# Will this change to a Trainium2 kernel pass its check?

The kernel runs 3 model parts in a row (unet, mamba780, pythia1b) on the 8 cores of one Trainium2 chip. It is written with Tile and Bass and kept as a source tree under src/, which a build step joins into one file. The check builds it, runs it in the instruction-level simulator with the race detector on, and compares the outputs with a reference. The source before the change passes.

## The change

~~~diff
--- a/src/mamba/config.py
+++ b/src/mamba/config.py
@@ -11,5 +11,5 @@
 }
 GA, TV, TP, PARAM_ROWS = 0, 12, 24, 32
 ORDER = (2, 0, 1)
-PG, Z, DT, U, WO, END = 32, 38, 44, 50, 56, 57
+PG, Z, DT, U, WO, END = 32, 38, 44, 51, 57, 58
 
--- a/src/mamba/weights.py
+++ b/src/mamba/weights.py
@@ -1,6 +1,6 @@
 from concourse import bass
 from src.common import stream
-from src.mamba.config import GA, PG, TP, TV
+from src.mamba.config import GA, PG, TP, TV, U
 def by_tiles(dst, src):
     head = src[0:1280].rearrange("(r x) c -> r x c", x=160)
     yield dst[:, 0:8], head[:, 0:128].rearrange("r x c -> x r c")
@@ -9,16 +9,19 @@
     yield dst[:, 10], src[1280:1408]
     yield dst[0:96, 11], src[1440:1536]
     yield dst[96:128, 11], src[1408:1440]
-def run(kit):
+def inputs(kit):
     m, ins, core = kit.m, kit.ins, kit.core["sync"]
-    u, at = ins["mamba780_w_u"], PG
+    at = PG
     for dst, src in (
-        (m["mpg"], u[:, 3072:3328]),
+        (m["mpg"], ins["mamba780_w_u"][:, 3072:3328]),
         (m["mz"][:, :, 0:384], ins["mamba780_w_z"]),
         (m["mz"][:, :, 384:390], ins["mamba780_w_dt"][:, bass.ds(core * 6, 6)]),
-        (m["mu"], u[:, bass.ds(core * 384, 384)]),
     ):
         at = stream.issue(kit, at, by_tiles(dst, src))
+    return at
+def rest(kit):
+    m, ins, core = kit.m, kit.ins, kit.core["sync"]
+    at = stream.issue(kit, U, by_tiles(m["mu"], ins["mamba780_w_u"][:, bass.ds(core * 384, 384)]))
     wo = ins["mamba780_w_o"].rearrange("(r p k) c -> p r (k c)", p=128, k=3)
     return stream.issue(kit, at, [(m["mwo"].rearrange("p (r k) c -> p r (k c)", k=3), wo)])
 PARAM_LOADS = 6 + 2 + 4
--- a/src/pythia/config.py
+++ b/src/pythia/config.py
@@ -17,5 +17,5 @@
 }
 PARAMS = (("g_a", 16), ("b_a", 16), ("g_m", 16), ("b_m", 16), ("b_o", 16), ("b_down", 16), ("b_up", 8))
 GA, BA, GM, BM, BO, BD, BU = 0, 16, 32, 48, 64, 80, 96
-K, V, QKV, UP, OUT, DOWN, END = 57, 58, 59, 62, 66, 67, 71
+K, V, QKV, UP, OUT, DOWN, END = 50, 58, 59, 62, 66, 67, 71
 
--- a/src/schedule.py
+++ b/src/schedule.py
@@ -19,9 +19,10 @@
     weights.projections(kit, "kq")
     stream.hold(kit, recv[2], 112)
     weights.projections(kit, "v")
-    at = mamba_weights.run(kit)
+    at = mamba_weights.inputs(kit)
+    pythia_weights.cache(kit, "pK", at)
     stream.hold(kit, recv[4], 16)
-    pythia_weights.cache(kit, "pK", at)
+    mamba_weights.rest(kit)
     stream.hold(kit, recv[5], 48)
     pythia_weights.cache(kit, "pV", V)
     pythia_weights.first(kit)
--- a/src/unet/conv.py
+++ b/src/unet/conv.py
@@ -9,18 +9,21 @@
 def bias(kit, out, row, cols, width, **flags):
     ones = kit.m["ones"][0 : row.shape[0], 0:1].to_broadcast([row.shape[0], width])
     return kit.nc.tensor.matmul(out, row[:, cols], ones, **flags)
-def part(kit, w, row, ps, lo, hi, tiles, residual, silu=None):
+def part(kit, w, row, ps, lo, hi, tiles, residual, silu=None, load=None):
     nc, m, s = kit.nc, kit.m, kit.s
     if tiles[0] == 0:
-        if silu is not None:
+        if load is not None:
             nc.tensor.wait_ge(s.act, silu + 1)
         bias(kit, ps, row, slice(0, 128), hi - lo, start=True, stop=False)
-    for t in tiles:
-        if silu is not None:
-            nc.tensor.wait_ge(s.act, silu + share.chunk(t))
-        for j, slot in enumerate(taps(t)):
-            stop = t == 9 and j == 2 and not residual
-            mm = nc.tensor.matmul(ps, w[:, slot, 0:128], m["hp"][:, t, 1 + lo + j : 1 + hi + j], start=False, stop=stop)
+    order = [(t, j) for t in tiles for j in range(3)] if load is None else [(t, j) for j in range(3) for t in tiles]
+    for t, j in order:
+        if load is not None:
+            if j == 0:
+                nc.tensor.wait_ge(s.act, silu + share.chunk(t))
+            if t == 0:
+                nc.tensor.wait_ge(s.ring[(load + 2 * j) % 8], 16 * ((load + 2 * j) // 8 + 1))
+        stop = (t, j) == (9, 2) and not residual
+        mm = nc.tensor.matmul(ps, w[:, taps(t)[j], 0:128], m["hp"][:, t, 1 + lo + j : 1 + hi + j], start=False, stop=stop)
     if residual and tiles[-1] == 9:
         for b in range(lo // 128, (hi + 127) // 128):
             a, z = max(lo, 128 * b), min(hi, 128 * b + 128)
@@ -50,9 +53,9 @@
     banks = [kit.ps[i] for i in BANKS[rnd - 1]]
     p0, p1, rem = banks[0][:, 0:cut], banks[2][:, 0 : 512 - cut], banks[3][0:32]
     pe.wait_ge(s.par[1], 112)
-    for i in range(6):
+    part(kit, w, row, p0, 0, cut, range(10), residual, n.act - 8, load).then_inc(s.pe)
+    for i in (1, 3, 5):
         pe.wait_ge(s.ring[(load + i) % 8], 16 * ((load + i) // 8 + 1))
-    part(kit, w, row, p0, 0, cut, range(10), residual, n.act - 8).then_inc(s.pe)
     rest(kit, w, banks[1], n.act - 4)
     part(kit, w, row, p1, cut, 512, range(4), residual)
     pe.wait_ge(s.dve, n.dve + 3)
--- a/src/unet/weights.py
+++ b/src/unet/weights.py
@@ -24,10 +24,10 @@
         loads.append((dst[:, 24 + 2 * j : 26 + 2 * j], rows[:, 128:160].rearrange("r (k t) c -> r k (t c)", t=2)))
     loads = [(d.rearrange("p t c -> p (t c)"), s) for d, s in loads]
     if at == C1:
-        at = stream.issue(kit, at, loads[:2])
+        at = stream.issue(kit, at, loads[:4])
         biases(kit)
         stream.hold(kit, kit.s.recv[0], 32)
-        loads = loads[2:]
+        loads = loads[4:]
     return stream.issue(kit, at, loads)
 def convs(kit):
     begin(kit)
~~~

## Review

The change reorders ring loads in src/schedule.py, renumbers slots in two config files and splits the conv waits by tap in src/unet/conv.py. In which order are the ring loads issued, and where do the holds stand between them in src/schedule.py?

~~~text
$ cat -n src/schedule.py | sed -n '1,80p'
1	from src.common import consts, pe, stream
2	from src.common.kit import N
3	from src.mamba import block, handover, out, prenorm, proj
4	from src.mamba import plan as mamba_plan
5	from src.mamba import weights as mamba_weights
6	from src.pythia import block as pythia_block
7	from src.pythia import cache, norm
8	from src.pythia import plan as pythia_plan
9	from src.pythia import weights as pythia_weights
10	from src.pythia.config import END, OUT, V
11	from src.unet import attn, conv, intake, output, weights
12	from src.unet import plan as unet_plan
13	GRANTS = 8
14	ROWS = [*consts.ROWS, *unet_plan.ROWS, *mamba_plan.ROWS, *pythia_plan.ROWS]
15	def early_loads(kit):
16	    recv = kit.s.recv
17	    weights.convs(kit)
18	    stream.hold(kit, recv[2], 64)
19	    weights.projections(kit, "kq")
20	    stream.hold(kit, recv[2], 112)
21	    weights.projections(kit, "v")
22	    at = mamba_weights.run(kit)
23	    stream.hold(kit, recv[4], 16)
24	    pythia_weights.cache(kit, "pK", at)
25	    stream.hold(kit, recv[5], 48)
26	    pythia_weights.cache(kit, "pV", V)
27	    pythia_weights.first(kit)
28	def unet(kit, n):
29	    n = consts.build(kit, n)
30	    early_loads(kit)
31	    n = intake.run(kit, n)
32	    n = conv.first(kit, n, mamba_weights.params)
33	    n = conv.second(kit, n, pythia_weights.parameters)
34	    n = attn.run(kit, n)
35	    pe.warm(kit, 2, 16)
36	    n = output.run(kit, n)
37	    return cache.turn(kit, n, range(6), (2, 6))
38	def settle(kit, n):
39	    g, s = kit.nc.gpsimd, kit.s
40	    for lane, count in ((5, 64), (6, 64), (7, 16)):
41	        g.wait_ge(s.recv[lane], count)
42	        g.sem_inc(s.rows, 1)
43	    g.wait_ge(s.recv[0], 128)
44	    g.wait_ge(s.sent, n.sent)
45	    g.wait_ge(s.gone, 16 * GRANTS)
46	    for i in range(8):
47	        g.wait_ge(s.ring[i], 16 * ((END - 1 - i) // 8 + 1))
48	    g.sem_inc(s.settled, 1)
49	def run(kit):
50	    s, m, done = kit.s, kit.m, {}
51	    with kit.tc.tile_critical(name="all", done=done):
52	        n = unet(kit, N())
53	        turned = n.pe
54	        n = norm.setup(kit, n, 4)
55	        n = prenorm.setup(kit, n)
56	        pe.warm(kit, 1, 12)
57	        n = block.project(kit, n)
58	        stream.hold(kit, s.pe, turned)
59	        at = pythia_weights.rest(kit, "pwo", OUT)
60	        at = pythia_weights.rest(kit, "pdB", at)
61	        for name, group in (("pdA", 8), ("pdC", 17)):
62	            stream.hold(kit, s.pe, n.pe - proj.PE_END + group)
63	            at = pythia_weights.rest(kit, name, at)
64	        n = block.scan(kit, n)
65	        values = n.pool - 5
66	        rows = n
67	        n, qkv = pythia_block.project(kit, n)
68	        stream.hold(kit, s.pe, qkv.pe)
69	        pythia_weights.rest(kit, "pdD", at)
70	        n = pythia_block.attend(kit, n, qkv, values)
71	        settle(kit, n)
72	        done[s.act, rows.act] = [m["y0n"]]
73	        done[s.pool, rows.pool] = [m["y0n"]]
74	        done[s.act, n.act] = done[s.dve, n.dve] = [m["orow"]]
75	        done[s.pool, n.pool] = []
76	        for i, b in enumerate((2, 0, 1)):
77	            done[s.rows, i + 1] = [m[f"Z{b}"]]
78	        done[s.settled, 1] = [ap for name, ap in m.items() if name not in ("y0n", "orow", "Z0", "Z1", "Z2")] + kit.ps
79	    handover.store(kit)
80	    for b in (2, 0, 1):
~~~

Which semaphore does the issue function in src/common/stream.py increment for each load number, and what does the hold function wait for?

~~~text
$ cat -n src/common/stream.py | sed -n '1,13p'
1	from src.common.kit import RING
2	def hold(kit, sem, value):
3	    kit.nc.sync.wait_ge(sem, value)
4	def issue(kit, first, loads, engine=None):
5	    q, ring = engine or kit.nc.sync, kit.s.ring
6	    loads = list(loads)
7	    for i, (dst, src) in enumerate(loads, first):
8	        if i >= RING:
9	            q.wait_ge(ring[i % RING], 16 * (i // RING))
10	        q.dma_start(out=dst, in_=src).then_inc(ring[i % RING], 16)
11	    return first + len(loads)
12	def rows(tensor):
13	    return tensor.rearrange("(t p) c -> p t c", p=128)
~~~

In src/schedule.py the sync hold on recv[4] stood before the pK load and the Mamba loads stood before that hold; stream.issue waits on ring[i % RING] only. For the Mamba tiles, what rows, widths and starts does src/mamba/plan.py set for mu, mwo, mz and mpg?

~~~text
$ cat -n src/mamba/plan.py | sed -n '1,62p'
1	from src.common.arena import BF16, F32, M_OUT, M_PRE, M_PROJ, M_SSD, P_AT, P_END, U_IN, U_O
2	D = 168064
3	S = 5120
4	V = 69824
5	C = 209312
6	ROWS = [
7	    ("mz", 51200, (128, 12, 392), BF16, U_IN, M_PROJ),
8	    ("mu", 60608, (128, 12, 384), BF16, U_IN, M_PROJ),
9	    ("mpg", V, (128, 12, 256), BF16, U_IN, M_PROJ),
10	    ("mwo", 76928, (128, 24, 192), BF16, U_IN, M_OUT),
11	    ("G0", 30720, (128, 10, 512), BF16, U_O, M_SSD),
12	    ("y0n", D, (128, 4, 1536), BF16, M_SSD, P_END),
13	    ("xg", D + 12288, (128, 12, 384), BF16, M_PRE, M_PROJ),
14	    ("up", D + 21504, (128, 5, 388), BF16, M_PROJ, M_PROJ),
15	    ("uS", D + 25408, (128, 5, 384), BF16, M_PROJ, P_AT),
16	    ("sz", D + 29248, (128, 3, 384), BF16, M_PROJ, P_AT),
17	    ("rbc", D + 31552, (128, 384), F32, M_PRE, M_PROJ),
18	    ("t1", D + 33088, (128, 384), F32, M_SSD, P_AT),
19	    ("yb", D + 34624, (128, 384), BF16, M_SSD, P_AT),
20	    ("sqb", 40960, (128, 10, 384), BF16, M_PRE, M_PRE),
21	    ("dup", D, (128, 384), BF16, M_PRE, M_PRE),
22	    ("dg", 0, (128, 20, 128), BF16, M_PRE, M_PROJ),
23	    ("gob", 50912, (128, 3), BF16, U_IN, P_AT),
24	    ("mrows", 50560, (128, 128), BF16, U_IN, M_PRE),
25	    ("pm", S, (128, 36), F32, M_PRE, P_AT),
26	    ("rst", S + 160, (128, 3), F32, M_PRE, M_PROJ),
27	    ("mrs", S + 192, (128, 3, 2), F32, M_OUT, P_AT),
28	    ("dtb", 50816, (128, 6), BF16, U_IN, M_PROJ),
29	    ("alog", 50848, (128, 6), BF16, U_IN, M_PROJ),
30	    ("skp", 50880, (128, 6), BF16, U_IN, P_AT),
31	    ("aneg", S + 320, (128, 6), F32, M_PRE, M_PROJ),
32	    ("wts", S + 352, (128, 10), BF16, M_PRE, M_PRE),
33	    ("dx", S + 384, (128, 3, 6), F32, M_PROJ, M_PROJ),
34	    ("dl", S + 480, (128, 3, 6), F32, M_PROJ, M_PROJ),
35	    ("dt", S + 576, (128, 3, 6), F32, M_PROJ, P_AT),
36	    ("dA", S + 672, (128, 3, 6), F32, M_PROJ, M_SSD),
37	    ("lr", S + 768, (128, 3, 6), F32, M_PROJ, M_SSD),
38	    ("nlr", S + 864, (128, 3, 6), F32, M_PROJ, P_AT),
39	    ("elr", S + 960, (128, 3, 6), F32, M_PROJ, P_AT),
40	    ("dte", S + 1056, (128, 3, 6), F32, M_PROJ, M_SSD),
41	    ("ec", S + 1152, (128, 3, 6), F32, M_PROJ, P_AT),
42	    ("dAb", C, (128, 2, 18), BF16, M_PROJ, P_AT),
43	    ("trib", C + 96, (128, 128), BF16, U_IN, P_AT),
44	    ("vT", S + 1312, (128, 3, 384), BF16, M_PROJ, P_AT),
45	    ("vdt", S + 3616, (128, 3, 384), BF16, M_PROJ, P_AT),
46	    ("vs", S + 5920, (128, 3, 384), BF16, M_PROJ, P_AT),
47	    ("fd", S + 8224, (128, 6, 128), BF16, M_PROJ, P_AT),
48	    ("lk", 47136, (128, 2, 6, 128), BF16, M_PROJ, P_AT),
49	    ("vde", V, (128, 2, 384), BF16, M_SSD, M_SSD),
50	    ("pn", V + 1536, (128, 2, 128), BF16, M_SSD, M_SSD),
51	    ("gT", V + 2048, (128, 3, 128), BF16, M_SSD, P_AT),
52	    ("H", V + 2816, (128, 2, 384), BF16, M_SSD, P_AT),
53	    ("ys", V + 4352, (128, 3, 400), BF16, M_SSD, P_AT),
54	    ("Y2", 40960, (128, 8, 386), BF16, M_PROJ, M_OUT),
55	    ("Y0", D + 12288, (128, 8, 386), BF16, M_SSD, P_AT),
56	    ("Y1", D + 18464, (128, 8, 386), BF16, M_SSD, P_AT),
57	    ("xres", C + 352, (128, 3, 192), BF16, M_SSD, P_AT),
58	    ("yo", C + 1504, (128, 3, 192), BF16, M_SSD, P_AT),
59	    ("Z2", 27648, (128, 8, 192), BF16, M_OUT, P_END),
60	    ("Z0", 30720, (128, 8, 192), BF16, M_OUT, P_END),
61	    ("Z1", 0, (128, 8, 192), BF16, M_OUT, P_END),
62	]
~~~

For the Pythia tiles, what rows, widths and starts does src/pythia/plan.py set for pK and pV?

~~~text
$ cat -n src/pythia/plan.py | sed -n '1,45p'
1	from src.common.arena import BF16, F32, M_SSD, P_AT, P_END, P_FF, P_LN, P_QKV, U_IN, U_O
2	C = 206848
3	T = 40960
4	ROWS = [
5	    ("pK", 86144, (128, 24, 256), BF16, U_IN, U_O),
6	    ("pV", 98432, (128, 24, 256), BF16, U_IN, P_AT),
7	    ("pqkv", 110720, (128, 16, 768), BF16, U_IN, P_QKV),
8	    ("pup", 135296, (128, 16, 1024), BF16, U_IN, P_FF),
9	    ("KT", 15360, (128, 24, 2, 128), BF16, U_O, P_AT),
10	    ("pwo", 86144, (128, 2, 2048), BF16, M_SSD, P_FF),
11	    ("pdB", 94336, (128, 1, 2048), BF16, M_SSD, P_FF),
12	    ("pdA", 51200, (128, 2, 2048), BF16, M_SSD, P_FF),
13	    ("pdC", 60608, (128, 2, 2048), BF16, M_SSD, P_FF),
14	    ("pdD", 110720, (128, 3, 2048), BF16, P_AT, P_FF),
15	    ("prows", C, (128, 128), BF16, U_IN, P_LN),
16	    ("brow", C + 256, (1, 768), BF16, U_IN, P_QKV),
17	    ("cs", C + 1792, (128, 2, 32), BF16, U_IN, P_QKV),
18	    ("pp", C + 1920, (128, 112), F32, U_O, P_END),
19	    ("xh", 3072, (128, 12, 32), F32, P_LN, P_LN),
20	    ("xs", 192704, (128, 12, 32), BF16, P_LN, P_END),
21	    ("hA", 68800, (128, 16, 32), BF16, P_LN, P_QKV),
22	    ("hM", 69824, (128, 16, 32), BF16, P_LN, P_FF),
23	    ("xgain", 40960, (128, 16, 32), F32, P_LN, P_LN),
24	    ("lst", 211968, (128, 32), F32, P_LN, P_LN),
25	    ("qkvp", 199616, (128, 3, 256), BF16, P_QKV, P_QKV),
26	    ("rt", 59392, (128, 4, 2, 32), F32, P_QKV, P_QKV),
27	    ("qT", 4608, (128, 2, 32), BF16, P_QKV, P_AT),
28	    ("s32", 4736, (128, 32), F32, P_QKV, P_AT),
29	    ("prod", 4864, (128, 2, 32), F32, P_QKV, P_AT),
30	    ("qkvT", 39936, (128, 6, 32), F32, P_QKV, P_AT),
31	    ("pTb", 40704, (128, 32), BF16, P_AT, P_AT),
32	    ("mixT", 40768, (128, 2, 32), BF16, P_AT, P_FF),
33	    ("sx", 40896, (32, 8), F32, P_AT, P_AT),
34	    ("sall", 70848, (32, 132), F32, P_AT, P_AT),
35	    ("pr", 68800, (32, 132), F32, P_AT, P_AT),
36	    ("upS", T, (128, 1024), BF16, P_QKV, P_FF),
37	    ("dsb", T + 2048, (128, 2048), BF16, P_FF, P_FF),
38	    ("pre", 3072, (128, 8, 32), F32, P_AT, P_FF),
39	    ("hid", 4096, (128, 8, 32), BF16, P_AT, P_FF),
40	    ("part", 59392, (128, 16, 24), BF16, P_END, P_END),
41	    ("fin", 3072, (128, 16, 24), BF16, P_END, P_END),
42	    ("orow", T, (24, 2048), BF16, P_END, P_END),
43	    ("bsum", C + 2368, (128, 16), F32, U_O, P_END),
44	    ("GP", 33792, (128, 8, 384), BF16, P_LN, P_END),
45	]
~~~

The plans give pK, mu and mwo U_IN as their first phase, and pK at 86144 meets mwo's end 76928 plus 9216 without sharing. Which taps of c1 and c2 does each ring load in src/unet/weights.py fill?

~~~text
$ cat -n src/unet/weights.py | sed -n '1,53p'
1	from concourse import bass
2	from src.common import stream
3	from src.unet.config import C1, C2, HEAD_PARAMS, PARAMS, ROWS, WK, WQ, WV, X
4	def row(kit, name):
5	    vec = kit.ins["unet_" + name]
6	    return vec if len(vec.shape) == 2 else vec.unsqueeze(0)
7	def begin(kit):
8	    m = kit.m
9	    stream.issue(kit, X, [(m["xo"], kit.ins["unet_x"].rearrange("(b p) c -> p b c", p=128))])
10	    for i, name in enumerate(PARAMS):
11	        kit.nc.scalar.dma_start(out=m["urow"][i : i + 1], in_=row(kit, name)).then_inc(kit.s.par[0], 16)
12	def biases(kit):
13	    q, m = kit.nc.sync, kit.m
14	    for name, dst, i in ROWS:
15	        q.dma_start(out=m[dst][i : i + 1], in_=row(kit, name)).then_inc(kit.s.par[1], 16)
16	    for i, name in enumerate(HEAD_PARAMS):
17	        vec = kit.ins["unet_" + name].rearrange("(t k) -> t k", k=128)
18	        q.dma_start(out=m["hrow"][10 * i : 10 * i + 10], in_=vec).then_inc(kit.s.par[1], 16)
19	def conv(kit, name, at):
20	    dst, loads = kit.m[name], []
21	    for j in range(3):
22	        rows = kit.ins["unet_w_" + name][j].rearrange("(r x) c -> r x c", x=160)
23	        loads.append((dst[:, 8 * j : 8 * j + 8], rows[:, 0:128].rearrange("r (k t) c -> r k (t c)", t=8)))
24	        loads.append((dst[:, 24 + 2 * j : 26 + 2 * j], rows[:, 128:160].rearrange("r (k t) c -> r k (t c)", t=2)))
25	    loads = [(d.rearrange("p t c -> p (t c)"), s) for d, s in loads]
26	    if at == C1:
27	        at = stream.issue(kit, at, loads[:2])
28	        biases(kit)
29	        stream.hold(kit, kit.s.recv[0], 32)
30	        loads = loads[2:]
31	    return stream.issue(kit, at, loads)
32	def convs(kit):
33	    begin(kit)
34	    conv(kit, "c1", C1)
35	    for lane in range(3):
36	        stream.hold(kit, kit.s.recv[lane], 32)
37	    conv(kit, "c2", C2)
38	def heads(kit, name, at):
39	    core, loads = kit.core["sync"], []
40	    for lo, col in ((0, core * 128), (128, core // 4 * 128 + 1024)):
41	        dst = kit.m["w" + name][:, :, lo : lo + 128]
42	        rows = kit.ins["unet_w_" + name][:, bass.ds(col, 128)].rearrange("(r x) c -> r x c", x=160)
43	        loads.append((dst[:, 0:8], rows[:, 0:128].rearrange("r x c -> x r c")))
44	        loads += [(dst[:, 8 + a], rows[:, 128 + 16 * a : 144 + 16 * a]) for a in range(2)]
45	    return stream.issue(kit, at, loads)
46	def projections(kit, names):
47	    if "sync" not in kit.core:
48	        kit.core["sync"] = kit.nc.sync.partition_id()
49	    for name in names:
50	        at = heads(kit, name, {"k": WK, "q": WQ, "v": WV}[name])
51	    if "v" in names:
52	        src = kit.ins["unet_w_o"].rearrange("(t p) c -> p t c", p=128)
53	        stream.issue(kit, at, [(kit.m["wo"], src)])
~~~

In src/unet/conv.py the change splits one wait over six loads into three plus three; which tap slot does each matmul read, and what stands around part and rest?

~~~text
$ cat -n src/unet/conv.py | sed -n '1,80p'
1	from src.common import exchange, groupnorm, groups
2	from src.common import pe as pe_warm
3	from src.unet import share
4	from src.unet.config import B2, B3, C1, C2, EPS, G2, G3
5	BANKS = ((5, 6, 7, 0, 1), (2, 3, 4, 5, 6))
6	IDLE = (2, 7)
7	def taps(t):
8	    return [8 * j + t if t < 8 else 16 + 2 * j + t for j in range(3)]
9	def bias(kit, out, row, cols, width, **flags):
10	    ones = kit.m["ones"][0 : row.shape[0], 0:1].to_broadcast([row.shape[0], width])
11	    return kit.nc.tensor.matmul(out, row[:, cols], ones, **flags)
12	def part(kit, w, row, ps, lo, hi, tiles, residual, silu=None):
13	    nc, m, s = kit.nc, kit.m, kit.s
14	    if tiles[0] == 0:
15	        if silu is not None:
16	            nc.tensor.wait_ge(s.act, silu + 1)
17	        bias(kit, ps, row, slice(0, 128), hi - lo, start=True, stop=False)
18	    for t in tiles:
19	        if silu is not None:
20	            nc.tensor.wait_ge(s.act, silu + share.chunk(t))
21	        for j, slot in enumerate(taps(t)):
22	            stop = t == 9 and j == 2 and not residual
23	            mm = nc.tensor.matmul(ps, w[:, slot, 0:128], m["hp"][:, t, 1 + lo + j : 1 + hi + j], start=False, stop=stop)
24	    if residual and tiles[-1] == 9:
25	        for b in range(lo // 128, (hi + 127) // 128):
26	            a, z = max(lo, 128 * b), min(hi, 128 * b + 128)
27	            mm = nc.tensor.matmul(ps[:, a - lo : z - lo], m["xo"][:, b, 0:128], m["identb"][:, a % 128 : a % 128 + z - a], start=False, stop=z == hi)
28	    return mm
29	def rest(kit, w, ps, silu):
30	    nc, m, s = kit.nc, kit.m, kit.s
31	    i = 0
32	    for t in range(10):
33	        nc.tensor.wait_ge(s.act, silu + share.chunk(t))
34	        for j, slot in enumerate(taps(t)):
35	            g = groups.group(i)
36	            mm = nc.tensor.matmul(ps[g], w[:, slot, 128:160], m["hp"][:, t, 1 + j : 513 + j], start=i < 4, stop=i >= 26)
37	            i += 1
38	    mm.then_inc(s.pe)
39	def total(kit, row, out, residual):
40	    nc, m, s = kit.nc, kit.m, kit.s
41	    nc.tensor.matmul(out, m["sel4"], m["rp"], start=True, stop=False)
42	    for b in range(4 if residual else 0):
43	        nc.tensor.matmul(out[:, 128 * b : 128 * b + 128], m["xo"][:, b, 128:160], m["identb"], start=False, stop=False)
44	    bias(kit, out, row, slice(128, 160), 512, start=False, stop=True).then_inc(s.pe)
45	def run(kit, n, rnd, name, load, residual):
46	    nc, m, s = kit.nc, kit.m, kit.s
47	    v, pe, a, g = nc.vector, nc.tensor, nc.scalar, nc.gpsimd
48	    w, row = m[name], m[name.replace("c", "crow")]
49	    (_, cut), _ = share.parts(rnd)
50	    banks = [kit.ps[i] for i in BANKS[rnd - 1]]
51	    p0, p1, rem = banks[0][:, 0:cut], banks[2][:, 0 : 512 - cut], banks[3][0:32]
52	    pe.wait_ge(s.par[1], 112)
53	    for i in range(6):
54	        pe.wait_ge(s.ring[(load + i) % 8], 16 * ((load + i) // 8 + 1))
55	    part(kit, w, row, p0, 0, cut, range(10), residual, n.act - 8).then_inc(s.pe)
56	    rest(kit, w, banks[1], n.act - 4)
57	    part(kit, w, row, p1, cut, 512, range(4), residual)
58	    pe.wait_ge(s.dve, n.dve + 3)
59	    total(kit, row, rem, residual)
60	    part(kit, w, row, p1, cut, 512, range(4, 10), residual).then_inc(s.pe)
61	    pe_warm.warm(kit, IDLE[rnd - 1], 4)
62	    v.wait_ge(s.sent, n.sent)
63	    v.wait_ge(s.pe, n.pe + 1)
64	    v.tensor_copy(m["hs"][:, 0:cut], p0).then_inc(s.dve)
65	    v.bn_stats(m["bn"][:, 0, 0:6], p0).then_inc(s.dve)
66	    v.wait_ge(s.pe, n.pe + 2)
67	    v.tensor_copy(m["rp"], banks[1]).then_inc(s.dve)
68	    v.wait_ge(s.pe, n.pe + 3)
69	    v.tensor_copy(m["hr"], rem).then_inc(s.dve)
70	    v.bn_stats(m["bn"][0:32, 1, 0:6], rem).then_inc(s.dve)
71	    at = groupnorm.moments(kit, n._replace(dve=n.dve + 5), 1, 1).dve
72	    g.wait_ge(s.credit[0], 16 * rnd)
73	    g.wait_ge(s.dve, n.dve + 1)
74	    share.main(kit, rnd, 0)
75	    g.wait_ge(s.dve, n.dve + 4)
76	    share.rem(kit, rnd, 0)
77	    share.rem(kit, rnd, 1)
78	    a.wait_ge(s.sent, n.sent)
79	    a.wait_ge(s.pe, n.pe + 4)
80	    a.copy(m["hs"][:, cut:512], p1).then_inc(s.act)
~~~

The new act waits use share.chunk(t) with j equal to 0 only; which counts does share.chunk return in src/unet/share.py, and who raises the count per channel tile?

~~~text
$ cat -n src/unet/share.py | sed -n '1,43p'
1	from src.common import exchange
2	from src.common.kit import ACT, ALU
3	from src.unet.config import SPLIT
4	COUNT = (32, 64, 112)
5	CHUNKS = (0, 2, 4, 7, 10)
6	def parts(rnd):
7	    return (0, SPLIT[rnd]), (SPLIT[rnd], 512)
8	def chunk(t):
9	    return 1 + (t >= 2) + (t >= 4) + (t >= 7)
10	def send_main(kit, rnd, lane, dst, src):
11	    (exchange.send_woven if rnd < 2 else exchange.send)(kit, lane, dst[:, 0:8], src)
12	def send_rem(kit, rnd, lane, dst, src):
13	    if rnd < 2:
14	        exchange.send_woven(kit, lane, dst[:, 8:10], src)
15	    else:
16	        exchange.send_rem(kit, lane, dst, src)
17	def affine(kit, rnd):
18	    aff, dst = kit.m["aff"][:, rnd], kit.m["AF"][:, rnd]
19	    send_main(kit, rnd, 2, dst, aff[:, 0])
20	    send_rem(kit, rnd, 2, dst, aff[0:32, 1])
21	def main(kit, rnd, i):
22	    lo, hi = parts(rnd)[i]
23	    send_main(kit, rnd, i, kit.m["G"][:, :, lo:hi], kit.m["hs"][:, lo:hi])
24	def rem(kit, rnd, i):
25	    lo, hi = parts(rnd)[i]
26	    send_rem(kit, rnd, i, kit.m["G"][:, :, lo:hi], kit.m["hr"][:, lo:hi])
27	def normalize(kit, n, rnd):
28	    v, m, s = kit.nc.vector, kit.m, kit.s
29	    af = m["AF"][:, rnd]
30	    v.wait_ge(s.recv[2], COUNT[rnd])
31	    for i, (lo, hi) in enumerate(parts(rnd)):
32	        v.wait_ge(s.recv[i], COUNT[rnd])
33	        for t in range(10):
34	            v.tensor_scalar(m["hp"][:, t, 2 + lo : 2 + hi], m["G"][:, t, lo:hi], af[:, t, 0:1], af[:, t, 1:2], ALU.mult, ALU.add).then_inc(s.dve)
35	    return n._replace(dve=n.dve + 20)
36	def silu(kit, n, rnd):
37	    a, m, s = kit.nc.scalar, kit.m, kit.s
38	    for i, (lo, hi) in enumerate(parts(rnd)):
39	        for c in range(4):
40	            a.wait_ge(s.dve, n.dve - 20 + 10 * i + CHUNKS[c + 1])
41	            tiles = m["hp"][:, CHUNKS[c] : CHUNKS[c + 1], 2 + lo : 2 + hi]
42	            a.activation(tiles, tiles, ACT.Silu).then_inc(s.act)
43	    return n._replace(act=n.act + 8)
~~~

The slot constants U, WO and K moved in two config files; what are the other constants in src/unet/config.py, such as C1, C2 and the projection slots?

~~~text
$ cat -n src/unet/config.py | sed -n '1,17p'
1	EPS = 1e-06
2	SPEC = ("core_a", "core_b", "hbm")
3	PARAMS = ("g_r1", "b_r1", "g_r2", "b_r2", "g_at", "b_at")
4	G1, B1, G2, B2, G3, B3 = range(6)
5	ROWS = (("b_c1c", "crow1", 0), ("time", "crow1", 1), ("b_c2c", "crow2", 0), ("b_o", "urow_o", 0))
6	SHARDS = {
7	    "unet_x": (None, SPEC),
8	    "unet_w_c1": (None, None, SPEC),
9	    "unet_w_c2": (None, None, SPEC),
10	    "unet_w_o": (None, SPEC),
11	    "unet_time": (None, SPEC),
12	    **{"unet_" + n: (SPEC,) for n in PARAMS + ("b_c1c", "b_c2c", "b_o")},
13	}
14	HEAD_PARAMS = ("b_q", "b_k", "b_v")
15	BQ, BK, BV = range(3)
16	SPLIT = (256, 254, 252)
17	X, C1, C2, WK, WQ, WV, WO, END = 0, 1, 7, 13, 19, 25, 31, 32
~~~

The new numbering moves K to 50, U to 51 and WO to 57. Which lines in src/ wait on the ring semaphores, and with which load numbers, so that each consumer can be matched with its load?

~~~text
$ grep -rnE 'ring|stream\.|config import' src
src/mamba/proj.py:4:from src.mamba.config import DT, PG, U, Z
src/mamba/proj.py:10:        kit.nc.tensor.wait_ge(kit.s.ring[load % 8], 16 * (load // 8 + 1))
src/mamba/handover.py:2:from src.mamba.config import COLS
src/mamba/weights.py:3:from src.mamba.config import GA, PG, TP, TV
src/mamba/weights.py:21:        at = stream.issue(kit, at, by_tiles(dst, src))
src/mamba/weights.py:23:    return stream.issue(kit, at, [(m["mwo"].rearrange("p (r k) c -> p r (k c)", k=3), wo)])
src/mamba/ssd.py:5:from src.mamba.config import ORDER
src/mamba/out.py:4:from src.mamba.config import COLS, EPS, WO
src/mamba/out.py:20:    pe.wait_ge(s.ring[WO % 8], 16 * (WO // 8 + 1))
src/mamba/prenorm.py:3:from src.mamba.config import EPS, GA, PARAM_ROWS, TP, TV
src/pythia/norm.py:4:from src.pythia.config import BA, BD, BM, BO, EPS, GA, GM
src/pythia/final.py:4:from src.pythia.config import FIRST
src/pythia/attn.py:4:from src.pythia.config import FIRST, QKV, V
src/pythia/attn.py:11:        pe.wait_ge(s.ring[load % 8], 16 * (load // 8 + 1))
src/pythia/attn.py:101:    nc.tensor.wait_ge(s.ring[V % 8], 16 * (V // 8 + 1))
src/pythia/weights.py:2:from src.pythia.config import PARAMS, QKV
src/pythia/weights.py:5:    return stream.issue(kit, at, [(kit.m[name], src.rearrange("b one r e -> r (b one) e"))])
src/pythia/weights.py:8:    loads = [(m["pqkv"][:, :, 256 * i : 256 * i + 256], stream.rows(ins["pythia1b_w_" + n])) for i, n in enumerate("qkv")]
src/pythia/weights.py:9:    at = stream.issue(kit, QKV, loads)
src/pythia/weights.py:10:    src = stream.rows(ins["pythia1b_w_up"])
src/pythia/weights.py:11:    return stream.issue(kit, at, [(m["pup"][:, 4 * i : 4 * i + 4], src[:, 4 * i : 4 * i + 4]) for i in range(4)])
src/pythia/weights.py:14:    down = stream.rows(ins["pythia1b_w_down"])
src/pythia/weights.py:15:    src = {"pwo": stream.rows(ins["pythia1b_w_o"]), "pdA": down[:, 0:2], "pdB": down[:, 2:3], "pdC": down[:, 3:5], "pdD": down[:, 5:8]}
src/pythia/weights.py:16:    return stream.issue(kit, at, [(m[name], src[name])])
src/pythia/ffn.py:3:from src.pythia.config import BU, DOWN, FIRST, OUT, UP
src/pythia/ffn.py:9:        pe.wait_ge(s.ring[load % 8], 16 * (load // 8 + 1))
src/pythia/ffn.py:42:        pe.wait_ge(s.ring[load % 8], 16 * (load // 8 + 1))
src/pythia/ffn.py:50:    pe.wait_ge(s.ring[OUT % 8], 16 * (OUT // 8 + 1))
src/pythia/cache.py:1:from src.pythia.config import K
src/pythia/cache.py:5:    nc.tensor.wait_ge(s.ring[K % 8], 16 * (K // 8 + 1))
src/schedule.py:10:from src.pythia.config import END, OUT, V
src/schedule.py:18:    stream.hold(kit, recv[2], 64)
src/schedule.py:20:    stream.hold(kit, recv[2], 112)
src/schedule.py:23:    stream.hold(kit, recv[4], 16)
src/schedule.py:25:    stream.hold(kit, recv[5], 48)
src/schedule.py:47:        g.wait_ge(s.ring[i], 16 * ((END - 1 - i) // 8 + 1))
src/schedule.py:58:        stream.hold(kit, s.pe, turned)
src/schedule.py:62:            stream.hold(kit, s.pe, n.pe - proj.PE_END + group)
src/schedule.py:68:        stream.hold(kit, s.pe, qkv.pe)
src/common/kit.py:19:        self.ring = [tc.alloc_semaphore(f"ring{i}") for i in range(RING)]
(61 lines in all)
~~~

src/mamba/proj.py imports DT, PG, U and Z and waits at line 10 on ring[load % 8]. Which loads does each projection group wait for, and do the renumbered U loads 51 to 56 still match those waits?

~~~text
$ cat -n src/mamba/proj.py | sed -n '1,78p'
1	from src.common import exchange
2	from src.common.kit import ACT, ALU
3	from src.mamba import decay, prenorm
4	from src.mamba.config import DT, PG, U, Z
5	PE_END, ACT_END, DVE_END, POOL_END = 22, 26, 32, 3
6	Z_PE, Z_ACT, Z_DVE = {2: 4, 0: 6, 1: 8}, {2: 3, 0: 5, 1: 6}, {2: 2, 0: 4, 1: 5}
7	Z_BANK = {2: 2, 0: 3, 1: 4}
8	def weights(kit, first):
9	    for load in range(first, first + 6):
10	        kit.nc.tensor.wait_ge(kit.s.ring[load % 8], 16 * (load // 8 + 1))
11	def tile(kit, bank, w, lo, xg_at=None):
12	    nc, m, s = kit.nc, kit.m, kit.s
13	    for t in range(12):
14	        if xg_at is not None:
15	            nc.tensor.wait_ge(s.dve, xg_at + t)
16	        mm = nc.tensor.matmul(kit.ps[bank][:, 0:384], w[:, t, lo : lo + 128], m["xg"][:, t], start=t == 0, stop=t == 11)
17	    mm.then_inc(s.pe)
18	def gate(kit, b):
19	    nc, m = kit.nc, kit.m
20	    for t in range(12):
21	        mm = nc.tensor.matmul(kit.ps[Z_BANK[b]][:, 0:390], m["xg"][:, t, 128 * b : 128 * b + 128], m["mz"][:, t, 0:390], start=t == 0, stop=t == 11)
22	    mm.then_inc(kit.s.pe)
23	def conv(kit, bank, k):
24	    nc, m = kit.nc, kit.m
25	    for j in range(4):
26	        mm = nc.tensor.matmul(kit.ps[bank][:, 0:384], m["dg"][:, 4 * k + j], m["up"][:, k, j : j + 384], start=j == 0, stop=j == 3)
27	    mm.then_inc(kit.s.pe)
28	def turn(kit, bank, k, chunks):
29	    nc, m = kit.nc, kit.m
30	    for i, b in enumerate(chunks):
31	        mm = nc.tensor.transpose(kit.psb(bank)[:, 128 * i : 128 * i + 128], m["uS"][:, k, 128 * b : 128 * b + 128], m["identb"])
32	    mm.then_inc(kit.s.pe)
33	def run_pe(kit, n, xg_at):
34	    nc, m, s = kit.nc, kit.m, kit.s
35	    pe = nc.tensor
36	    act, dve = (lambda k: pe.wait_ge(s.act, n.act + k)), (lambda k: pe.wait_ge(s.dve, n.dve + k))
37	    weights(kit, PG)
38	    act(0)
39	    tile(kit, 0, m["mpg"], 0, xg_at)
40	    prenorm.row(kit, n._replace(pe=n.pe + 1))
41	    tile(kit, 1, m["mpg"], 128)
42	    weights(kit, Z)
43	    weights(kit, DT)
44	    gate(kit, 2)
45	    dve(1)
46	    conv(kit, 5, 3)
47	    gate(kit, 0)
48	    dve(3)
49	    act(1)
50	    conv(kit, 6, 4)
51	    gate(kit, 1)
52	    weights(kit, U)
53	    tile(kit, 0, m["mu"], 0)
54	    act(4)
55	    for b in range(3):
56	        part = slice(128 * b, 128 * b + 128)
57	        mm = pe.matmul(kit.ps[7][:, part], m["uS"][:, 3, part], m["uS"][:, 4, part], start=True, stop=True)
58	    mm.then_inc(s.pe)
59	    turn(kit, 5, 3, (0, 1))
60	    tile(kit, 1, m["mu"], 128)
61	    dve(7)
62	    flat = m["dA"].rearrange("p b h -> p (b h)")
63	    pe.matmul(kit.ps[6][:, 0:18], m["tri"], flat, start=True, stop=True)
64	    pe.matmul(kit.ps[6][:, 32:50], m["onesf"][:, 0:1].to_broadcast([128, 128]), flat, start=True, stop=True).then_inc(s.pe)
65	    dve(8)
66	    act(3)
67	    conv(kit, 2, 0)
68	    act(6)
69	    dve(11)
70	    decay.products(kit, (3, 4), 2)
71	    tile(kit, 0, m["mu"], 256)
72	    dve(12)
73	    conv(kit, 1, 1)
74	    act(21)
75	    turn(kit, 2, 0, (0, 1, 2))
76	    dve(23)
77	    act(11)
78	    conv(kit, 5, 2)
~~~

In src/unet/weights.py, load plus 2j fills slots 8j to 8j+7 and load plus 2j+1 fills 24+2j and 25+2j, which taps(8) and taps(9) read; the changed part waits on the loads at even offsets, load plus 2j. src/unet/conv.py was printed up to line 80, within run; lines 81 to 109 were not printed. With which load numbers and residual flags do first and second call run, and does any wait on a weight load at an odd offset precede part?

~~~text
$ cat -n src/unet/conv.py | sed -n '80,109p'
80	    a.copy(m["hs"][:, cut:512], p1).then_inc(s.act)
81	    g.wait_ge(s.act, n.act + 1)
82	    share.main(kit, rnd, 1)
83	    v.wait_ge(s.act, n.act + 1)
84	    v.bn_stats(m["bn"][:, 0, 6:12], m["hs"][:, cut:512]).then_inc(s.dve)
85	    n = groupnorm.moments(kit, n._replace(pe=n.pe + 4, act=n.act + 1, dve=at + 1), 0, 2)
86	    gain, shift = ((G2, B2), (G3, B3))[rnd - 1]
87	    n = groupnorm.affine(kit, n, m["pc"][:, gain], m["pc"][:, shift], m["aff"][:, rnd], banks[4], EPS, IDLE[rnd - 1])
88	    pe_warm.warm(kit, IDLE[rnd - 1], 16)
89	    g.wait_ge(s.dve, n.dve)
90	    share.affine(kit, rnd)
91	    return n._replace(sent=n.sent + (144 if rnd == 2 else 96))
92	def first(kit, n, then):
93	    n = run(kit, n, 1, "c1", C1, False)
94	    then(kit)
95	    n = share.normalize(kit, n, 1)
96	    n = share.silu(kit, n, 1)
97	    kit.nc.gpsimd.wait_ge(kit.s.dve, n.dve)
98	    exchange.grant(kit, 0, [kit.m["G"]])
99	    return n
100	def second(kit, n, then):
101	    nc, m, s = kit.nc, kit.m, kit.s
102	    n = run(kit, n, 2, "c2", C2, True)
103	    (_, cut), _ = share.parts(2)
104	    banks = [kit.ps[i] for i in BANKS[1]]
105	    nc.scalar.wait_ge(s.dve, n.dve)
106	    for dst, ps in ((m["x2"][:, 0:cut], banks[0][:, 0:cut]), (m["x2"][:, cut:512], banks[2][:, 0 : 512 - cut]), (m["x2r"], banks[3][0:32])):
107	        nc.scalar.copy(dst, ps).then_inc(s.act)
108	    then(kit)
109	    return share.normalize(kit, n._replace(act=n.act + 3), 2)
~~~

Which direct waits on ring stand in src/ apart from the ones already printed?

~~~text
$ grep -rnE '\bring\[|PARAM_LOADS|\.ring\b|par\[' src
src/mamba/proj.py:10:        kit.nc.tensor.wait_ge(kit.s.ring[load % 8], 16 * (load // 8 + 1))
src/mamba/weights.py:24:PARAM_LOADS = 6 + 2 + 4
src/mamba/weights.py:39:        nc.scalar.dma_start(out=dst, in_=src).then_inc(kit.s.par[2], 16)
src/mamba/out.py:20:    pe.wait_ge(s.ring[WO % 8], 16 * (WO // 8 + 1))
src/mamba/prenorm.py:4:from src.mamba.weights import PARAM_LOADS
src/mamba/prenorm.py:8:    nc.tensor.wait_ge(s.par[2], 16 * PARAM_LOADS)
src/mamba/prenorm.py:12:    nc.scalar.wait_ge(s.par[2], 16 * PARAM_LOADS)
src/mamba/prenorm.py:36:        a.dma_start(out=m["dup"][96 + 16 * i : 112 + 16 * i], in_=x[0:16, 8 + i]).then_inc(s.par[3], 16)
src/mamba/prenorm.py:41:            v.wait_ge(s.par[3], 32)
src/pythia/norm.py:5:from src.pythia.weights import PARAM_LOADS
src/pythia/norm.py:9:    nc.tensor.wait_ge(s.par[4], 16 * PARAM_LOADS)
src/pythia/attn.py:5:from src.pythia.weights import PARAM_LOADS
src/pythia/attn.py:11:        pe.wait_ge(s.ring[load % 8], 16 * (load // 8 + 1))
src/pythia/attn.py:12:    pe.wait_ge(s.par[4], 16 * PARAM_LOADS)
src/pythia/attn.py:101:    nc.tensor.wait_ge(s.ring[V % 8], 16 * (V // 8 + 1))
src/pythia/weights.py:17:PARAM_LOADS = len(PARAMS) + 5
src/pythia/weights.py:20:    q, sem, at = nc.scalar, kit.s.par[4], 0
src/pythia/ffn.py:9:        pe.wait_ge(s.ring[load % 8], 16 * (load // 8 + 1))
src/pythia/ffn.py:42:        pe.wait_ge(s.ring[load % 8], 16 * (load // 8 + 1))
src/pythia/ffn.py:50:    pe.wait_ge(s.ring[OUT % 8], 16 * (OUT // 8 + 1))
src/pythia/cache.py:5:    nc.tensor.wait_ge(s.ring[K % 8], 16 * (K // 8 + 1))
src/schedule.py:47:        g.wait_ge(s.ring[i], 16 * ((END - 1 - i) // 8 + 1))
src/common/kit.py:19:        self.ring = [tc.alloc_semaphore(f"ring{i}") for i in range(RING)]
src/common/stream.py:5:    q, ring = engine or kit.nc.sync, kit.s.ring
src/common/stream.py:9:            q.wait_ge(ring[i % RING], 16 * (i // RING))
src/common/stream.py:10:        q.dma_start(out=dst, in_=src).then_inc(ring[i % RING], 16)
src/unet/intake.py:13:    nc.tensor.wait_ge(s.ring[X], 16)
src/unet/intake.py:35:    nc.tensor.wait_ge(s.par[0], 16 * k)
src/unet/intake.py:47:    nc.tensor.wait_ge(s.par[1], 112)
src/unet/output.py:11:    pe.wait_ge(s.ring[WO % 8], 16 * (WO // 8 + 1))
src/unet/attn.py:19:            pe.wait_ge(s.ring[load % 8], 16 * (load // 8 + 1))
src/unet/conv.py:52:    pe.wait_ge(s.par[1], 112)
src/unet/conv.py:54:        pe.wait_ge(s.ring[(load + i) % 8], 16 * ((load + i) // 8 + 1))
src/unet/weights.py:11:        kit.nc.scalar.dma_start(out=m["urow"][i : i + 1], in_=row(kit, name)).then_inc(kit.s.par[0], 16)
src/unet/weights.py:15:        q.dma_start(out=m[dst][i : i + 1], in_=row(kit, name)).then_inc(kit.s.par[1], 16)
src/unet/weights.py:18:        q.dma_start(out=m["hrow"][10 * i : 10 * i + 10], in_=vec).then_inc(kit.s.par[1], 16)
~~~

The grep over src/ shows the ring waits; before the first part of a convolution, the changed code waits for its weight loads on ring inside part alone, and src/unet/conv.py line 52 waits on par[1]. Does the check report the unguarded odd loads of conv.part?

## Verdict

1. Renumbering: K 50, U 51-56 and WO 57 match the new issue order. Consumers use these constants (cache.py line 5, proj.py line 52, out.py line 20), and stream.py lines 8-9 wait for load i-8 before load i, so lane counts hold.
2. Memory: mwo ends at 76928 + 9216 = 86144, where pK starts; pK, mu and mwo are live from U_IN. Moving pK before the recv[4] hold opens no overlap between them and adds no wait.
3. Activations: the j = 0 pass waits for act up to chunk(9) before taps 1 and 2; stop falls on the last matmul (tile 9 of tap 2 for c1, the last residual matmul for c2), so accumulation stays valid.
4. Weights: unet/weights.py fills slots 24+2j and 25+2j by load+2j+1. taps(8) and taps(9) read those slots. The old loop at conv.py lines 53-54 waited for six loads before part. The changed part waits for load+2j; load+1, load+3 and load+5 are awaited after p0's matmuls.
5. Other orders: par[1] (conv.py line 52) is queued before c1 loads 5 and 6, so it cannot prove load 6. Completion of load 5 does not prove the later load 6. The ring waits found by grep give PE no other proof before part. For c2, load 12 is likewise open.
6. The heaviest risk likely fires: tiles 8 and 9 of tap 2 read slots 28 and 29 unordered with load+5. An unwritten read is less likely, since hp arrives late.

Forecast: data race.

## The check

~~~text
tile_stack_unet_mamba780_pythia1b.py: 40 modules, 1897 lines
E   concourse.bass_interp.WorkerRaceCondition: Worker process crashed during simulation: 1 (exit code 1), 2 (exit code 1), 3 (exit code 1), 4 (exit code 1), 5 (exit code 1), 8 (exit code 1)
E   Worker 1 raised bass_rust.RaceCondition: Single-core race (core 0)
E   READ(timed_kernel/c1_106) without proper synchronization with prior op WRITE(timed_kernel/c1_106) that updates ring6 to 16, but this READ only waited on ring6 >= 0. The prior op is SDMA packets on HWDGE queue of SP (qSPDynamicHW) engines 0,1,2,3,4,5,6,7 (#13 on engine 0).
E   Prior Instruction I-292 :  SP DMACopy out=[dt.bfloat16@timed_kernel/c1_106_set+4480:[[4800, 128], [1, 1], [1, 320]]] in=[dt.bfloat16@unet_w_c1_set+430080:[[25600, 8], [320, 16], [1, 320]]] queue=qSPDynamicHW mode=Copy oob_is_err=True cce_op=AluOpType.bypass single_packet=False ant_dge_precooked=False  update:S[ring6]+=16 layer=timed_kernel
E   Current Instruction I-604 :  PE Matmult out=[dt.float32@bank5_set:[[512, 128], [1, 254]]] in=[dt.bfloat16@timed_kernel/hp_114_set+4131:[[5160, 128], [1, 254]], dt.bfloat16@timed_kernel/c1_106_set+4480:[[4800, 128], [1, 128]]] start_tensor_calc=False stop_tensor_calc=False tile_size=(128, 128) tile_position=(0, 0)  layer=timed_kernel
E   Prior WRITE AP: PhysicalAccessPattern(ap=[[4800, 128], [1, 1], [1, 320]], offset=4480, dtype=dt.bfloat16, dynamic_ap_info=None, memref='timed_kernel/c1_106', memsetref='timed_kernel/c1_106_set', shape_register=None, bass_ap=None)
E   Current READ AP: PhysicalAccessPattern(ap=[[4800, 128], [1, 128]], offset=4480, dtype=dt.bfloat16, dynamic_ap_info=None, memref='timed_kernel/c1_106', memsetref='timed_kernel/c1_106_set', shape_register=None, bass_ap=None)
E   Shadow view of prior WRITE:189
E   Shadow view of current READ:303
E   Prior Instruction Traceback:
E     File "test_sim_stack_unet_mamba780_pythia1b.py", line 1161, in test_tile_stack_unet_mamba780_pythia1b
E       _rtest()
E     File "test_sim_stack_unet_mamba780_pythia1b.py", line 867, in test_tile_stack_unet_mamba780_pythia1b
E       _ret = tile_stack_unet_mamba780_pythia1b_kernel(tc, ins, outs)
E     File "src/main.py:10, in tile_stack_unet_mamba780_pythia1b_kernel
E       schedule__run(kit)
E     File "src/schedule.py:53, in schedule__run
E       n = schedule__unet(kit, common_kit__N())
E     File "src/schedule.py:31, in schedule__unet
E       schedule__early_loads(kit)
E     File "src/schedule.py:17, in schedule__early_loads
E       unet_weights__convs(kit)
E     File "src/unet/weights.py:34, in unet_weights__convs
E       unet_weights__conv(kit, "c1", unet_config__C1)
E     File "src/unet/weights.py:31, in unet_weights__conv
E       return common_stream__issue(kit, at, loads)
E     File "src/common/stream.py:10, in common_stream__issue
E       q.dma_start(out=dst, in_=src).then_inc(ring[i % common_kit__RING], 16)
E   Current Instruction Traceback:
E     File "test_sim_stack_unet_mamba780_pythia1b.py", line 1161, in test_tile_stack_unet_mamba780_pythia1b
E       _rtest()
E     File "test_sim_stack_unet_mamba780_pythia1b.py", line 867, in test_tile_stack_unet_mamba780_pythia1b
E       _ret = tile_stack_unet_mamba780_pythia1b_kernel(tc, ins, outs)
E     File "src/main.py:10, in tile_stack_unet_mamba780_pythia1b_kernel
E       schedule__run(kit)
E     File "src/schedule.py:53, in schedule__run
E       n = schedule__unet(kit, common_kit__N())
E     File "src/schedule.py:33, in schedule__unet
E       n = unet_conv__first(kit, n, mamba_weights__params)
E     File "src/unet/conv.py:96, in unet_conv__first
...
E     File "src/unet/conv.py:26, in unet_conv__part
E       mm = nc.tensor.matmul(ps, w[:, unet_conv__taps(t)[j], 0:128], m["hp"][:, t, 1 + lo + j : 1 + hi + j], start=False, stop=stop)
E   caused by RuntimeError: in instruction I-604: OpDebugInfo(OpDebugInfoData { op_name: None, tensorizer_id: None, filename: Some("tile_stack_unet_mamba780_pythia1b.py"), lineno: Some(1496), bass_funcname: Some("unet_conv__part"), kernel_name: Some("test_tile_stack_unet_mamba780_pythia1b:timed_kernel"), 
E   (The other workers' errors are in this exception's `raised`, and on stderr.)
1 failed
~~~

## Finding the cause

The output answers yes: worker 1 reports a read of c1 at offset 4480, which is slot 28 at 160 elements per slot, waiting on ring6 >= 0 against load 6. Which exact lines now stand in part and run of src/unet/conv.py, where the odd wait belongs?

~~~text
$ cat -n src/unet/conv.py | sed -n '7,64p'
7	def taps(t):
8	    return [8 * j + t if t < 8 else 16 + 2 * j + t for j in range(3)]
9	def bias(kit, out, row, cols, width, **flags):
10	    ones = kit.m["ones"][0 : row.shape[0], 0:1].to_broadcast([row.shape[0], width])
11	    return kit.nc.tensor.matmul(out, row[:, cols], ones, **flags)
12	def part(kit, w, row, ps, lo, hi, tiles, residual, silu=None, load=None):
13	    nc, m, s = kit.nc, kit.m, kit.s
14	    if tiles[0] == 0:
15	        if load is not None:
16	            nc.tensor.wait_ge(s.act, silu + 1)
17	        bias(kit, ps, row, slice(0, 128), hi - lo, start=True, stop=False)
18	    order = [(t, j) for t in tiles for j in range(3)] if load is None else [(t, j) for j in range(3) for t in tiles]
19	    for t, j in order:
20	        if load is not None:
21	            if j == 0:
22	                nc.tensor.wait_ge(s.act, silu + share.chunk(t))
23	            if t == 0:
24	                nc.tensor.wait_ge(s.ring[(load + 2 * j) % 8], 16 * ((load + 2 * j) // 8 + 1))
25	        stop = (t, j) == (9, 2) and not residual
26	        mm = nc.tensor.matmul(ps, w[:, taps(t)[j], 0:128], m["hp"][:, t, 1 + lo + j : 1 + hi + j], start=False, stop=stop)
27	    if residual and tiles[-1] == 9:
28	        for b in range(lo // 128, (hi + 127) // 128):
29	            a, z = max(lo, 128 * b), min(hi, 128 * b + 128)
30	            mm = nc.tensor.matmul(ps[:, a - lo : z - lo], m["xo"][:, b, 0:128], m["identb"][:, a % 128 : a % 128 + z - a], start=False, stop=z == hi)
31	    return mm
32	def rest(kit, w, ps, silu):
33	    nc, m, s = kit.nc, kit.m, kit.s
34	    i = 0
35	    for t in range(10):
36	        nc.tensor.wait_ge(s.act, silu + share.chunk(t))
37	        for j, slot in enumerate(taps(t)):
38	            g = groups.group(i)
39	            mm = nc.tensor.matmul(ps[g], w[:, slot, 128:160], m["hp"][:, t, 1 + j : 513 + j], start=i < 4, stop=i >= 26)
40	            i += 1
41	    mm.then_inc(s.pe)
42	def total(kit, row, out, residual):
43	    nc, m, s = kit.nc, kit.m, kit.s
44	    nc.tensor.matmul(out, m["sel4"], m["rp"], start=True, stop=False)
45	    for b in range(4 if residual else 0):
46	        nc.tensor.matmul(out[:, 128 * b : 128 * b + 128], m["xo"][:, b, 128:160], m["identb"], start=False, stop=False)
47	    bias(kit, out, row, slice(128, 160), 512, start=False, stop=True).then_inc(s.pe)
48	def run(kit, n, rnd, name, load, residual):
49	    nc, m, s = kit.nc, kit.m, kit.s
50	    v, pe, a, g = nc.vector, nc.tensor, nc.scalar, nc.gpsimd
51	    w, row = m[name], m[name.replace("c", "crow")]
52	    (_, cut), _ = share.parts(rnd)
53	    banks = [kit.ps[i] for i in BANKS[rnd - 1]]
54	    p0, p1, rem = banks[0][:, 0:cut], banks[2][:, 0 : 512 - cut], banks[3][0:32]
55	    pe.wait_ge(s.par[1], 112)
56	    part(kit, w, row, p0, 0, cut, range(10), residual, n.act - 8, load).then_inc(s.pe)
57	    for i in (1, 3, 5):
58	        pe.wait_ge(s.ring[(load + i) % 8], 16 * ((load + i) // 8 + 1))
59	    rest(kit, w, banks[1], n.act - 4)
60	    part(kit, w, row, p1, cut, 512, range(4), residual)
61	    pe.wait_ge(s.dve, n.dve + 3)
62	    total(kit, row, rem, residual)
63	    part(kit, w, row, p1, cut, 512, range(4, 10), residual).then_inc(s.pe)
64	    pe_warm.warm(kit, IDLE[rnd - 1], 4)
~~~

Lines 23 and 24 of src/unet/conv.py wait at t equal to 0 for load+2j alone, and lines 57 and 58 wait for the odd loads after part has read them. Does moving each odd wait to t equal to 8 inside part clear the report and let the kernel pass?

The message names a PE read of c1 at offset 4480, slot 28 at 160 elements per slot, against a DMA that raises ring6 to 16; the PE had waited on ring6 >= 0. taps(8) gives slot 28 for j = 2, and src/unet/weights.py fills slots 28 and 29 with the sixth load, C1 + 5 = 6. The change removed the loop over six loads before the first part in run and put waits in part at t == 0 for load + 2 * j, which fills tiles 0 to 7. The waits for load + 1, load + 3 and load + 5 stand at conv.py lines 57-58, after part has issued the matmuls of tiles 8 and 9, so load 6 has no proof at that read.

~~~diff
--- a/src/unet/conv.py
+++ b/src/unet/conv.py
@@ -20,8 +20,9 @@
         if load is not None:
             if j == 0:
                 nc.tensor.wait_ge(s.act, silu + share.chunk(t))
-            if t == 0:
-                nc.tensor.wait_ge(s.ring[(load + 2 * j) % 8], 16 * ((load + 2 * j) // 8 + 1))
+            if t in (0, 8):
+                i = load + 2 * j + t // 8
+                nc.tensor.wait_ge(s.ring[i % 8], 16 * (i // 8 + 1))
         stop = (t, j) == (9, 2) and not residual
         mm = nc.tensor.matmul(ps, w[:, taps(t)[j], 0:128], m["hp"][:, t, 1 + lo + j : 1 + hi + j], start=False, stop=stop)
     if residual and tiles[-1] == 9:
@@ -54,8 +55,6 @@
     p0, p1, rem = banks[0][:, 0:cut], banks[2][:, 0 : 512 - cut], banks[3][0:32]
     pe.wait_ge(s.par[1], 112)
     part(kit, w, row, p0, 0, cut, range(10), residual, n.act - 8, load).then_inc(s.pe)
-    for i in (1, 3, 5):
-        pe.wait_ge(s.ring[(load + i) % 8], 16 * ((load + i) // 8 + 1))
     rest(kit, w, banks[1], n.act - 4)
     part(kit, w, row, p1, cut, 512, range(4), residual)
     pe.wait_ge(s.dve, n.dve + 3)
~~~

The kernel likely passes: each tap waits for its even load before tile 0 and for its odd load before tile 8, and rest and the second part follow these waits in PE order. The early pK load and the renumbered slots likely raise no further report.

~~~text
tile_stack_unet_mamba780_pythia1b.py: 40 modules, 1896 lines
Relative error of output 0 in the simulator: 3.721e-03
Relative error of output 1 in the simulator: 5.279e-03
Relative error of output 2 in the simulator: 6.104e-03
1 passed
~~~

The fix was run again with one part left out at a time (lines of the changed kernel):
- src/unet/conv.py:23: needed; without it: E   concourse.bass_interp.WorkerRaceCondition: Worker process crashed during simulation: 1 (exit code 1), 2 (exit code 1), 3 (exit code 1), 4 (exit code 1), 5 (exit code 1), 6 (exit code 1), 7 (exit c
- src/unet/conv.py:57: not needed, the check passes without it.

What is left of the fix, which passes:

~~~diff
--- a/src/unet/conv.py
+++ b/src/unet/conv.py
@@ -20,8 +20,9 @@
         if load is not None:
             if j == 0:
                 nc.tensor.wait_ge(s.act, silu + share.chunk(t))
-            if t == 0:
-                nc.tensor.wait_ge(s.ring[(load + 2 * j) % 8], 16 * ((load + 2 * j) // 8 + 1))
+            if t in (0, 8):
+                i = load + 2 * j + t // 8
+                nc.tensor.wait_ge(s.ring[i % 8], 16 * (i // 8 + 1))
         stop = (t, j) == (9, 2) and not residual
         mm = nc.tensor.matmul(ps, w[:, taps(t)[j], 0:128], m["hp"][:, t, 1 + lo + j : 1 + hi + j], start=False, stop=stop)
     if residual and tiles[-1] == 9:
~~~

## Why

In src/unet/weights.py, c1 load 6 fills slots 28 and 29, and stream.issue makes it raise ring6; taps(8) and taps(9) in src/unet/conv.py select those slots for tap 2. Of the weight loads, the changed part awaited only the even offsets; run awaited the odd ones after the first part. Worker 1 reported a PE matmul reading c1 at offset 4480, slot 28, having waited on ring6 >= 0. With the waits at tile 8 added, the check passed, with or without the later loop; with neither, a WorkerRaceCondition came back. The edit covers three loads per convolution at once, so the runs do not isolate load 6. In these versions the check failed where no PE wait for load 6 preceded the slot 28 read, and passed where one did.

Read before the verdict: src/schedule.py:1-80, src/common/stream.py:1-13, src/mamba/plan.py:1-62, src/pythia/plan.py:1-45, src/unet/weights.py:1-53, src/unet/conv.py:1-80, src/unet/share.py:1-43, src/unet/config.py:1-17, src/mamba/proj.py:1-78, src/unet/conv.py:80-109.
